# Will this change to a Trainium2 kernel pass its check?

The kernel runs 3 model parts in a row (ast, sdxl, stablelm) on the 8 cores of one Trainium2 chip. It is written with Tile and Bass and kept as a source tree under src/, which a build step joins into one file. The check builds it, runs it in the instruction-level simulator with the race detector on, and compares the outputs with a reference. The source before the change passes.

## The change

~~~diff
--- a/src/ast/attention.py
+++ b/src/ast/attention.py
@@ -9,9 +9,9 @@
 from src.common.shapes import CORES, PART, even_pieces
 from src.common.units import Attention, Unit
 def follow(env, i, cols):
-    columns = Gathered(env, f"a{i}.1", cfg.COLS)
+    columns = Gathered(env, f"a{i}.1", cfg.COLS, cfg.GATHER_WAVES)
     at = i * cfg.COLS
-    return Follow(env, env.tile("a.x")[:], env.tile(f"a{i}.n1")[:], "work0", cfg.EPS, columns.mine, columns.half, lambda k: cols.col("g_a", at + k), lambda k: cols.col("b_a", at + k))
+    return Follow(env, env.tile("a.x")[:], env.tile(f"a{i}.n1")[:], "work0", cfg.EPS, columns.mine, columns.size, lambda k: cols.col("g_a", at + k), lambda k: cols.col("b_a", at + k))
 def first(env, cols):
     ahead, x = follow(env, 0, cols), env.tile("a.x")
     with Section(env, "a0_norm") as s:
@@ -21,16 +21,16 @@
             ahead.added(at, size, s.do("dve", env.nc.vector.tensor_copy, x[:, here], env.tile("a.xin")[:, here]))
         ahead.end()
 def gather(env, i):
-    Gathered(env, f"a{i}.1", cfg.COLS).send()
+    Gathered(env, f"a{i}.1", cfg.COLS, cfg.GATHER_WAVES).send()
 def attend(env, i, cols):
-    source, weight = Gathered(env, f"a{i}.1", cfg.COLS), env.tile(f"a{i}.wqkv")
+    source, weight = Gathered(env, f"a{i}.1", cfg.COLS, cfg.GATHER_WAVES), env.tile(f"a{i}.wqkv")
     outs = [env.tile(f"a{i}.mu{u}") for u in range(3)]
     with Section(env, f"a{i}_attention") as s:
         banks = Banks(env)
         s.warm(banks.flat(3), cfg.WARM)
         made, columns = {}, [slice(j * PART, (j + 1) * PART) for j in range(3)]
         jobs = [Job(weight, columns[j], bank, lambda token, j=j: made.update({j: token})) for j, bank in enumerate((4, 6, 2))]
-        products.run(s, banks, source.group, jobs, products.halves(cfg.COLS), begun=env.stream.signal)
+        products.run(s, banks, source.group, jobs, source.rounds(), begun=env.stream.signal)
         keys = [qkv.key(s, banks, 4, part, slot, made[0], cols.col("b_k", i, part)) for slot, part in enumerate((LOW, HIGH))]
         queries = [qkv.query(s, banks, 6, part, unit, half, made[1], cols.col("b_q", i, part)) for unit, part, half in ((0, LOW, 0), (1, LOW, 1), (2, HIGH, None))]
         banks.release(4, 2, *keys)
@@ -38,8 +38,8 @@
         units = [Unit(u, slot, outs[u], (queries[u],), (keys[slot],), ()) for u, slot in enumerate((0, 0, 1))]
         work = Attention(s, banks, units)
         work.ahead(0, 0)
-        ready = qkv.value(s, banks, 2, PART, slice(0, 2), made[2], env.tile("vt0"), 7, cols.col("b_v", i))
-        work.ahead(0, 1, 2)
+        ready = qkv.value(s, banks, 2, PART, slice(0, 2), made[2], env.tile("vt0"), (6, 7), cols.col("b_v", i), lambda: work.ahead(0, 1))
+        work.ahead(0, 2)
         for unit in units:
             unit.ready_v = ready
         work.run()
--- a/src/ast/config.py
+++ b/src/ast/config.py
@@ -5,6 +5,7 @@
 WHOLE = 1
 HIDDEN = 3072 // CORES // PART
 WARM, WARM_UP, WARM_OUT, WARM_NORM, WARM_SUM = 18, 24, 6, 10, 8
+GATHER_WAVES = 3
 EPS = "eps5"
 PAIR, ALL = ("core_a", "core_b"), ("core_a", "core_b", "hbm")
 SHARDING = {
--- a/src/ast/mlp.py
+++ b/src/ast/mlp.py
@@ -9,13 +9,13 @@
 from src.common.shapes import PART
 from src.common.shares import Shares
 def follow(env, i, cols):
-    columns = Gathered(env, f"a{i}.2", cfg.COLS)
+    columns = Gathered(env, f"a{i}.2", cfg.COLS, cfg.GATHER_WAVES)
     at = i * cfg.COLS
-    return Follow(env, env.tile("a.x")[:], env.tile(f"a{i}.n2")[:], "work1", cfg.EPS, columns.mine, columns.half, lambda k: cols.col("g_m", at + k), lambda k: cols.col("b_m", at + k))
+    return Follow(env, env.tile("a.x")[:], env.tile(f"a{i}.n2")[:], "work1", cfg.EPS, columns.mine, columns.size, lambda k: cols.col("g_m", at + k), lambda k: cols.col("b_m", at + k))
 def gather(env, i):
-    Gathered(env, f"a{i}.2", cfg.COLS).send()
+    Gathered(env, f"a{i}.2", cfg.COLS, cfg.GATHER_WAVES).send()
 def forward(env, i, cols):
-    source, shares = Gathered(env, f"a{i}.2", cfg.COLS), Shares(env, f"a{i}", WAVES)
+    source, shares = Gathered(env, f"a{i}.2", cfg.COLS, cfg.GATHER_WAVES), Shares(env, f"a{i}", WAVES)
     weight = env.tile(f"a{i}.wup")
     with Section(env, f"a{i}_mlp") as s:
         banks = Banks(env)
--- a/src/ast/plan.py
+++ b/src/ast/plan.py
@@ -5,7 +5,7 @@
 from src.common.shapes import BF16, CORES, F32, HEAD, PART, SHARD
 FIRST_COLUMNS = cfg.LAYERS * 2 * cfg.COLS
 COLUMNS = cfg.LAYERS * (2 * cfg.COLS + 3 + cfg.HIDDEN)
-WAVES = (3, 3)
+WAVES = (3, 2, 1)
 def layer(i):
     a = f"a{i}"
     before, early = (("setup", "setup"), ("a0.sum", "a0.mnorm"))[i]
@@ -17,12 +17,12 @@
         Buffer(f"{a}.wup", [PART, cfg.COLS, cfg.HIDDEN * PART], BF16, mlp, f"{a}.up"),
         Buffer(f"{a}.wdown", [PART, cfg.HIDDEN, cfg.WIDTH], BF16, mlp, f"{a}.up"),
         Buffer(f"{a}.n1", [SHARD, cfg.WIDTH], BF16, before, f"{a}.norm"),
-        *gathered.buffers(f"{a}.1", cfg.COLS, SHARD, before, f"{a}.qkv", early),
+        *gathered.buffers(f"{a}.1", cfg.COLS, cfg.GATHER_WAVES, SHARD, before, f"{a}.qkv", early),
         *(Buffer(f"{a}.mu{u}", [HEAD, CORES, HALF], BF16, f"{a}.qkv", f"{a}.out") for u in range(2 * cfg.WHOLE + 1)),
         Buffer(f"{a}.mf", [HEAD, CORES, 2, HALF], BF16, f"{a}.qkv", f"{a}.out"),
         Buffer(f"{a}.ms", [HEAD, CORES, HALF], BF16, f"{a}.qkv", f"{a}.out"),
         Buffer(f"{a}.n2", [SHARD, cfg.WIDTH], BF16, f"{a}.out", f"{a}.mnorm"),
-        *gathered.buffers(f"{a}.2", cfg.COLS, SHARD, f"{a}.out", f"{a}.up", f"{a}.qkv"),
+        *gathered.buffers(f"{a}.2", cfg.COLS, cfg.GATHER_WAVES, SHARD, f"{a}.out", f"{a}.up", f"{a}.qkv"),
         Buffer(f"{a}.hid", [PART, cfg.HIDDEN, CORES * SHARD], BF16, f"{a}.up", f"{a}.up"),
         *shares.buffers(a, WAVES, f"{a}.mnorm", f"{a}.sum"),
     ]
--- a/src/common/follow.py
+++ b/src/common/follow.py
@@ -2,9 +2,9 @@
 from src.common.shapes import PART
 BANKS = ((4, 5), (6, 7))
 class Follow:
-    def __init__(self, env, x, normed, work, eps, columns, half, gain, bias, pick=slice(None)):
+    def __init__(self, env, x, normed, work, eps, columns, wave, gain, bias, pick=slice(None)):
         self.env, self.x, self.normed, self.work, self.eps = env, x, normed, work, eps
-        self.columns, self.half, self.gain, self.bias, self.pick = columns, half, gain, bias, pick
+        self.columns, self.wave, self.gain, self.bias, self.pick = columns, wave, gain, bias, pick
         self.rows, self.width = x.shape
     def begin(self, s, banks):
         self.s, self.norm = s, Norm(s, banks, self.env.tile(self.work), self.eps, self.rows)
@@ -15,10 +15,14 @@
     def end(self):
         self.norm.scale()
         blocks = self.normed.shape[1] // PART
-        halves = [range(at, min(at + self.half, blocks)) for at in range(0, blocks, self.half)]
-        applied = [self.apply(ks[0] * PART, (ks[-1] + 1) * PART) for ks in halves]
-        turned = [self.norm.turn(self.normed, ks, banks, needs) for ks, banks, needs in zip(halves, BANKS, applied)]
-        for ks, banks, (places, tokens) in zip(halves, BANKS, turned):
+        waves = [range(at, at + self.wave) for at in range(0, blocks, self.wave)]
+        applied = {}
+        for i, ks in enumerate(waves):
+            for j in (i, i + 1):
+                if j < len(waves) and j not in applied:
+                    applied[j] = self.apply(waves[j][0] * PART, (waves[j][-1] + 1) * PART)
+            banks = BANKS[i % 2]
+            places, tokens = self.norm.turn(self.normed, ks, banks, applied[i])
             self.norm.spread(ks, places, tokens, banks, self.columns, self.gain, self.bias, self.pick)
 class FollowRounded(Follow):
     def __init__(self, env, x, y, *rest, **more):
--- a/src/common/gathered.py
+++ b/src/common/gathered.py
@@ -1,28 +1,31 @@
 from src.common.arena import Buffer
 from src.common.shapes import BF16, CORES, PART
 GROUP = 4
-def buffers(tag, cols, sent, first, last, free):
-    half = [PART, cols // 2, sent]
+def buffers(tag, cols, waves, sent, first, last, free):
+    size = cols // waves
     return [
         b
-        for i in (0, 1)
+        for i in range(waves)
         for b in (
-            Buffer(f"{tag}.hs{i}", half, BF16, first, last),
-            Buffer(f"{tag}.h{i}", [PART, CORES, cols // 2, sent], BF16, free, last),
+            Buffer(f"{tag}.hs{i}", [PART, size, sent], BF16, first, last),
+            Buffer(f"{tag}.h{i}", [PART, CORES, size, sent], BF16, free, last),
         )
     ]
 class Gathered:
-    def __init__(self, env, tag, cols):
-        self.env, self.half = env, cols // 2
-        self.sent = [env.tile(f"{tag}.hs{i}") for i in (0, 1)]
-        self.every = [env.tile(f"{tag}.h{i}") for i in (0, 1)]
+    def __init__(self, env, tag, cols, waves):
+        self.env, self.size, self.waves = env, cols // waves, waves
+        assert self.size * waves == cols
+        self.sent = [env.tile(f"{tag}.hs{i}") for i in range(waves)]
+        self.every = [env.tile(f"{tag}.h{i}") for i in range(waves)]
     def mine(self, k):
-        return self.sent[k // self.half][:, k % self.half, :]
+        return self.sent[k // self.size][:, k % self.size, :]
     def send(self):
         flat = "p r k t -> p r (k t)", "p k t -> p (k t)"
         self.env.exchange.gather([(dst[:].rearrange(flat[0]), src[:].rearrange(flat[1])) for dst, src in zip(self.every, self.sent)])
+    def rounds(self):
+        return [range(at, at + self.size) for at in range(0, self.size * self.waves, self.size)]
     def tokens(self, k, cores, t=slice(None)):
-        return self.every[k // self.half][:, cores, k % self.half, t]
+        return self.every[k // self.size][:, cores, k % self.size, t]
     def group(self, k, i):
         return self.tokens(k, slice(i * GROUP, (i + 1) * GROUP))
 
--- a/src/common/mlp.py
+++ b/src/common/mlp.py
@@ -23,7 +23,7 @@
         return done
 def up(s, banks, source, depth, jobs):
     for first in range(0, len(jobs), len(PAIRS)):
-        rounds = [range(depth)] if first else products.halves(depth)
+        rounds = [range(depth)] if first else source.rounds()
         products.run(s, banks, source.group, jobs[first : first + len(PAIRS)], rounds, begun=None if first else s.env.stream.signal)
 def down(s, banks, hidden, weight, depth, shares, turn):
     env = s.env
--- a/src/common/products.py
+++ b/src/common/products.py
@@ -22,8 +22,6 @@
                     other()
             if last:
                 job.done(made)
-def halves(depth):
-    return [range(depth // 2), range(depth // 2, depth)]
 def pair(banks, bank, rows):
     return banks.view(bank, 2)[rows, :, :PIECE]
 def wide(ap):
--- a/src/common/qkv.py
+++ b/src/common/qkv.py
@@ -17,18 +17,19 @@
     if bias is None:
         return s.do("dve", env.nc.vector.tensor_scalar_mul, out, src, SCALE, needs=(made,))
     return s.do("dve", env.nc.vector.tensor_scalar, out=out, in0=src, scalar1=bias, scalar2=SCALE, op0=ALU.add, op1=ALU.mult, needs=(made,))
-def value(s, banks, bank, rows, slots, made, vt, spare, bias=None):
+def value(s, banks, bank, rows, slots, made, vt, spare, bias=None, between=lambda: None):
     env, half = s.env, TOKENS // PART // 2
     flat = evacuate(s, wide(vt[:rows, :]), pair(banks, bank, slice(0, rows)), bias, made)
     banks.release(bank, 2, flat)
-    out = banks.flat(spare)[:, : half * rows].rearrange("p (b n) -> p b n", n=rows)
+    between()
     tokens = []
-    for i in (0, 1):
+    for i, bank in enumerate(spare):
+        out = banks.flat(bank)[:, : half * rows].rearrange("p (b n) -> p b n", n=rows)
         for b in range(half):
             at = (i * half + b) * PART
-            turned = s.matmul(out[:, b, :], vt[:rows, at : at + PART], env.tile("ident")[:rows, :rows], needs=(flat, *banks.needs(spare)), mark=b == half - 1)
+            turned = s.matmul(out[:, b, :], vt[:rows, at : at + PART], env.tile("ident")[:rows, :rows], needs=(flat, *banks.needs(bank)), mark=b == half - 1)
         dst = env.tile("v")[:, i * half : (i + 1) * half, slots, :HEAD]
         tokens.append(s.do("act", env.nc.scalar.copy, dst, out.rearrange("p b (n e) -> p b n e", e=HEAD), needs=(turned,)))
-        banks.release(spare, 1, tokens[-1])
+        banks.release(bank, 1, tokens[-1])
     return tokens
 
--- a/src/common/rows.py
+++ b/src/common/rows.py
@@ -8,9 +8,10 @@
         follow.begin(s, banks)
         outs = [banks.flat(i)[:SHARD, :size] for i, (_, size) in enumerate(cuts)]
         s.warm(banks.flat(0), warm[0])
-        first = [(env.tile("ones")[:1, :SHARD], bias), *early]
         for out, (at, size) in zip(outs, cuts):
-            s.accumulate(out, [(lhs, rows[:, at : at + size]) for lhs, rows in first], stop=False, mark=False)
+            s.matmul(out, env.tile("ones")[:1, :SHARD], bias[:, at : at + size], stop=False)
+        for out, (at, size) in zip(outs, cuts):
+            s.accumulate(out, [(lhs, rows[:, at : at + size]) for lhs, rows in early], start=False, stop=False, mark=False)
         for out, (at, size) in zip(outs, cuts):
             made = s.accumulate(out, [(lhs, rows[:, at : at + size]) for lhs, rows in late], start=False)
             here = x[:, at : at + size]
--- a/src/common/units.py
+++ b/src/common/units.py
@@ -2,7 +2,7 @@
 from src.common.heads import HALF, UNIT
 from src.common.shapes import ACT, ALU, AXIS, BF16, F32, HEAD, PART, TOKENS
 BUFS = 2
-WARM = 8
+WARM = 4
 BLOCKS, CUTS = TOKENS // PART, UNIT // PART
 def buffers(first, last):
     return [
--- a/src/sdxl/attention.py
+++ b/src/sdxl/attention.py
@@ -10,12 +10,12 @@
 from src.sdxl import config as cfg, cross
 UNIT_SLOTS = (0, 0, 1, 1, 2)
 def follow(env, cols, before):
-    columns, (x, y) = Gathered(env, "s.1", cfg.COLS), before
-    return FollowRounded(env, x, y, env.tile("s.n1")[:], "work0", cfg.EPS, columns.mine, columns.half, lambda k: cols.col("g_a", k), lambda k: cols.col("b_a", k))
+    columns, (x, y) = Gathered(env, "s.1", cfg.COLS, cfg.GATHER_WAVES), before
+    return FollowRounded(env, x, y, env.tile("s.n1")[:], "work0", cfg.EPS, columns.mine, columns.size, lambda k: cols.col("g_a", k), lambda k: cols.col("b_a", k))
 def gather(env):
-    Gathered(env, "s.1", cfg.COLS).send()
+    Gathered(env, "s.1", cfg.COLS, cfg.GATHER_WAVES).send()
 def attend(env):
-    source, weight = Gathered(env, "s.1", cfg.COLS), env.tile("s.wqkv")
+    source, weight = Gathered(env, "s.1", cfg.COLS, cfg.GATHER_WAVES), env.tile("s.wqkv")
     outs = [env.tile(f"s.mu{u}") for u in range(len(UNIT_SLOTS))]
     with Section(env, "s_attention") as s:
         banks = Banks(env)
@@ -23,7 +23,7 @@
         made = {}
         def job(j, bank, rows=PART):
             return Job(weight, slice(j * PART, j * PART + rows), bank, lambda token: made.update({j: token}))
-        products.run(s, banks, source.group, [job(0, 4), job(1, 6), job(2, 2)], products.halves(cfg.COLS), begun=env.stream.signal)
+        products.run(s, banks, source.group, [job(0, 4), job(1, 6), job(2, 2)], source.rounds(), begun=env.stream.signal)
         keys = [qkv.key(s, banks, bank, part, slot, made[j]) for slot, (j, bank, part) in enumerate(((0, 4, LOW), (0, 4, HIGH), (2, 2, LOW)))]
         places = ((1, 6, LOW, 0), (1, 6, LOW, 1), (1, 6, HIGH, 0), (1, 6, HIGH, 1), (2, 2, HIGH, None))
         queries = [qkv.query(s, banks, bank, part, unit, half, made[j]) for unit, (j, bank, part, half) in enumerate(places)]
@@ -34,8 +34,8 @@
         work = Attention(s, banks, units)
         beside = iter([lambda b=b: work.ahead(0, b) for b in range(3)])
         products.run(s, banks, source.group, [job(4, 6, HEAD), job(3, 4)], [range(cfg.COLS)], beside=beside)
-        ready = qkv.value(s, banks, 6, HEAD, slice(2, 3), made[4], env.tile("vt1"), 7)
-        ready += qkv.value(s, banks, 4, PART, slice(0, 2), made[3], env.tile("vt0"), 7)
+        ready = qkv.value(s, banks, 6, HEAD, slice(2, 3), made[4], env.tile("vt1"), (7, 7))
+        ready += qkv.value(s, banks, 4, PART, slice(0, 2), made[3], env.tile("vt0"), (7, 7))
         for unit in units:
             unit.ready_v = ready
         work.run()
--- a/src/sdxl/config.py
+++ b/src/sdxl/config.py
@@ -7,6 +7,7 @@
 MINE = (WHOLE + 1) * HEAD
 HIDDEN = 5120 // CORES // PART
 WARM, WARM_UP, WARM_OUT, WARM_NORM, WARM_SUM = 18, 24, 6, 10, 8
+GATHER_WAVES = 5
 EPS = "eps5"
 PAIR, ALL = ("core_a", "core_b"), ("core_a", "core_b", "hbm")
 SHARDING = {
--- a/src/sdxl/mlp.py
+++ b/src/sdxl/mlp.py
@@ -9,12 +9,12 @@
 from src.sdxl import config as cfg
 from src.sdxl.plan import WAVES
 def follow(env, cols):
-    columns = Gathered(env, "s.2", cfg.COLS)
-    return Follow(env, env.tile("s.x")[:], env.tile("s.n2")[:], "work0", cfg.EPS, columns.mine, columns.half, lambda k: cols.col("g_m", k), lambda k: cols.col("b_m", k))
+    columns = Gathered(env, "s.2", cfg.COLS, cfg.GATHER_WAVES)
+    return Follow(env, env.tile("s.x")[:], env.tile("s.n2")[:], "work0", cfg.EPS, columns.mine, columns.size, lambda k: cols.col("g_m", k), lambda k: cols.col("b_m", k))
 def gather(env):
-    Gathered(env, "s.2", cfg.COLS).send()
+    Gathered(env, "s.2", cfg.COLS, cfg.GATHER_WAVES).send()
 def forward(env, cols):
-    source, shares = Gathered(env, "s.2", cfg.COLS), Shares(env, "s", WAVES)
+    source, shares = Gathered(env, "s.2", cfg.COLS, cfg.GATHER_WAVES), Shares(env, "s", WAVES)
     gate, lin = env.tile("s.wgate"), env.tile("s.wup")
     with Section(env, "s_mlp") as s:
         banks = Banks(env)
--- a/src/sdxl/plan.py
+++ b/src/sdxl/plan.py
@@ -4,7 +4,7 @@
 from src.common.shapes import BF16, CORES, F32, HEAD, PART, SHARD
 from src.sdxl import config as cfg
 COLUMNS = 6 * cfg.COLS + 2 * cfg.HIDDEN
-WAVES = (5, 5)
+WAVES = (4, 3, 2, 1)
 SLOTS = cfg.WHOLE + 1
 def memory():
     return [
@@ -19,7 +19,7 @@
 def cross():
     pairs = cfg.WIDTH // PART
     return [
-        Buffer("s.wcq", [PART, cfg.COLS, cfg.WIDTH], BF16, "s.qkv", "s.cross"),
+        Buffer("s.wcq", [PART, cfg.COLS, cfg.WIDTH], BF16, "a1.up", "s.cross"),
         Buffer("s.wco", [PART, cfg.COLS, cfg.WIDTH], BF16, "s.qkv", "s.cout"),
         Buffer("s.cn", [SHARD, cfg.WIDTH], BF16, "s.out", "s.cross"),
         Buffer("s.ch", [PART, cfg.COLS, SHARD], BF16, "s.out", "s.cross"),
@@ -38,21 +38,21 @@
         *cross(),
         Buffer("s.x", [SHARD, cfg.WIDTH], F32, "s.norm", "s.sum"),
         Buffer("s.wqkv", [PART, cfg.COLS, 3 * cfg.MINE], BF16, "a1.qkv", "s.qkv"),
-        Buffer("s.wof", [PART, CORES, cfg.WIDTH], BF16, "s.qkv", "s.out"),
-        Buffer("s.wos", [HEAD, CORES // 2, cfg.WIDTH], BF16, "s.qkv", "s.out"),
+        Buffer("s.wof", [PART, CORES, cfg.WIDTH], BF16, "a1.qkv", "s.out"),
+        Buffer("s.wos", [HEAD, CORES // 2, cfg.WIDTH], BF16, "a1.qkv", "s.out"),
         Buffer("s.wgate", [PART, cfg.COLS, cfg.HIDDEN * PART], BF16, "s.attn", "s.up"),
         Buffer("s.wup", [PART, cfg.COLS, cfg.HIDDEN * PART], BF16, "s.attn", "s.up"),
         Buffer("s.wdown", [PART, cfg.HIDDEN, cfg.WIDTH], BF16, "s.attn", "s.up"),
         Buffer("s.n1", [SHARD, cfg.WIDTH], BF16, "a1.sum", "s.norm"),
-        *gathered.buffers("s.1", cfg.COLS, SHARD, "a1.sum", "s.qkv", "a1.mnorm"),
+        *gathered.buffers("s.1", cfg.COLS, cfg.GATHER_WAVES, SHARD, "a1.sum", "s.qkv", "a1.mnorm"),
         *(Buffer(f"s.mu{u}", [HEAD, CORES, HALF], BF16, "s.qkv", "s.out") for u in range(2 * cfg.WHOLE + 1)),
         Buffer("s.mf", [PART, CORES, 2, HALF], BF16, "s.attn", "s.out"),
         Buffer("s.ms", [HEAD, CORES, HALF], BF16, "s.attn", "s.out"),
         Buffer("s.n2", [SHARD, cfg.WIDTH], BF16, "s.cout", "s.mnorm"),
-        *gathered.buffers("s.2", cfg.COLS, SHARD, "s.cout", "s.up", "s.cross"),
+        *gathered.buffers("s.2", cfg.COLS, cfg.GATHER_WAVES, SHARD, "s.cout", "s.up", "s.cross"),
         Buffer("s.hid", [PART, cfg.HIDDEN, CORES * SHARD], BF16, "s.up", "s.up"),
         *shares.buffers("s", WAVES, "s.mnorm", "s.sum"),
         Buffer("y1", [SHARD, cfg.WIDTH], BF16, "s.sum", "s.publish"),
-        Buffer("y1.all", [SHARD, CORES, cfg.WIDTH], BF16, "s.up", "l.out"),
+        Buffer("y1.all", [SHARD, CORES, cfg.WIDTH], BF16, "s.sum", "l.out"),
     ]
 
--- a/src/stablelm/attention.py
+++ b/src/stablelm/attention.py
@@ -8,18 +8,18 @@
 from src.stablelm.plan import EARLIEST, MEETINGS, ROWS
 from src.stablelm.project import BLOCKS, Projection
 def follow(env, cols, before):
-    columns, (x, y) = Gathered(env, "l", cfg.COLS), before
+    columns, (x, y) = Gathered(env, "l", cfg.COLS, cfg.GATHER_WAVES), before
     gain, bias = (lambda k: cols.col("g_a", k)), (lambda k: cols.col("b_a", k))
-    return FollowRounded(env, x, y, env.tile("l.n")[:], "work1", cfg.EPS, columns.mine, columns.half, gain, bias, slice(1, SHARD, 2))
+    return FollowRounded(env, x, y, env.tile("l.n")[:], "work1", cfg.EPS, columns.mine, columns.size, gain, bias, slice(1, SHARD, 2))
 def gather(env):
-    Gathered(env, "l", cfg.COLS).send()
+    Gathered(env, "l", cfg.COLS, cfg.GATHER_WAVES).send()
 def attend(env, cols):
     mixed = [env.tile(f"l.m{j}") for j in range(BLOCKS)]
     outs = [mixed[i // 2][i % 2 * HEAD : (i % 2 + 1) * HEAD, :] for i in range(cfg.HEADS)]
     with Section(env, "l_attention") as s:
         banks = Banks(env)
         s.warm(banks.flat(0), cfg.WARM)
-        work = Projection(s, banks, cols, Gathered(env, "l", cfg.COLS))
+        work = Projection(s, banks, cols, Gathered(env, "l", cfg.COLS, cfg.GATHER_WAVES))
         work.products()
         heads = Heads(s, banks, work.ready, outs)
         heads.run()
--- a/src/stablelm/config.py
+++ b/src/stablelm/config.py
@@ -7,6 +7,7 @@
 MINE = HEADS * HEAD
 TURNED = 16
 WARM = 16
+GATHER_WAVES = 4
 EPS = "eps6"
 ALL = ("core_a", "core_b", "hbm")
 SHARDING = {
--- a/src/stablelm/plan.py
+++ b/src/stablelm/plan.py
@@ -26,7 +26,7 @@
         *columns.buffers("l", COLUMNS, "l.vectors", "l.vectors", "l.qkv"),
         *tables(),
         Buffer("l.n", [SHARD, cfg.WIDTH], BF16, "s.sum", "l.norm"),
-        *gathered.buffers("l", cfg.COLS, cfg.SENT, "s.sum", "l.qkv", "s.mnorm"),
+        *gathered.buffers("l", cfg.COLS, cfg.GATHER_WAVES, cfg.SENT, "s.sum", "l.qkv", "s.down"),
         Buffer("l.wqkv", [PART, cfg.COLS, 3 * cfg.MINE], BF16, "s.up", "l.qkv"),
         Buffer("l.wo", [PART, cfg.COLS, cfg.MINE], BF16, "s.up", "l.out"),
         *(Buffer(f"l.flat{i}", [PART, cfg.TOKENS], BF16, "l.qkv", "l.qkv") for i in range(4)),
~~~

## Review

Nothing has been printed yet beyond the change itself, which regroups the gathers into waves, moves buffer lifetimes and splits the value turn over banks. Which files make up the source tree, so that the bank and section code can be located?

~~~text
$ wc -l src/*
    1 src/NAME
   57 src/ast/attention.py
   21 src/ast/config.py
   30 src/ast/layer.py
   33 src/ast/mlp.py
   40 src/ast/plan.py
   46 src/ast/weights.py
  206 src/build.py
   52 src/common/arena.py
   19 src/common/banks.py
   26 src/common/columns.py
   24 src/common/consts.py
   14 src/common/env.py
   18 src/common/exchange.py
   49 src/common/follow.py
   27 src/common/gathered.py
   42 src/common/heads.py
   20 src/common/matmul.py
   42 src/common/mlp.py
   46 src/common/norm.py
   30 src/common/products.py
    4 src/common/project.py
   33 src/common/qkv.py
   19 src/common/rows.py
   70 src/common/section.py
   18 src/common/shapes.py
   54 src/common/shares.py
   32 src/common/softmax.py
   18 src/common/stream.py
  100 src/common/units.py
   48 src/main.py
   16 src/schedule.py
   54 src/sdxl/attention.py
   19 src/sdxl/config.py
   82 src/sdxl/cross.py
   35 src/sdxl/layer.py
   29 src/sdxl/memory.py
   33 src/sdxl/mlp.py
   57 src/sdxl/plan.py
   36 src/sdxl/weights.py
   50 src/stablelm/attention.py
   79 src/stablelm/causal.py
   15 src/stablelm/config.py
   15 src/stablelm/layer.py
   39 src/stablelm/plan.py
   50 src/stablelm/project.py
   45 src/stablelm/rotary.py
   19 src/stablelm/weights.py
 1912 total
~~~

The listing shows 48 small files, with src/common/section.py at 70 lines. Which waits, marks and defaults do matmul, accumulate and do in src/common/section.py set, as the value turn uses them?

~~~text
$ cat -n src/common/section.py | sed -n '1,70p'
1	ENGINES = ("pe", "act", "dve", "pool")
2	class Token:
3	    def __init__(self, engine, value):
4	        self.engine, self.value = engine, value
5	class Semaphores:
6	    def __init__(self, env, sets=2):
7	        self.sets = [{e: env.tc.alloc_semaphore(f"section{i}_{e}") for e in ENGINES} for i in range(sets)]
8	        self.turn = 0
9	    def take(self):
10	        self.turn += 1
11	        return self.sets[self.turn % len(self.sets)]
12	class Section:
13	    def __init__(self, env, name):
14	        self.env, self.name, self.sems = env, name, env.semaphores.take()
15	        nc = env.nc
16	        self.queues = {"pe": nc.tensor, "act": nc.scalar, "dve": nc.vector, "pool": nc.gpsimd}
17	        self.count, self.seen, self.tiles = dict.fromkeys(ENGINES, 0), {}, {}
18	        self.last = {e: {} for e in ENGINES}
19	        self.open = {e: set() for e in ENGINES}
20	    def __enter__(self):
21	        self.done = {}
22	        self.body = self.env.tc.tile_critical(name=self.name, done=self.done)
23	        self.body.__enter__()
24	        return self
25	    def __exit__(self, *error):
26	        assert error[0] or not any(self.open.values()), f"{self.name}: the last matmul does not count"
27	        for engine in ENGINES:
28	            for name, value in self.last[engine].items():
29	                self.done.setdefault((self.sems[engine], value), []).append(self.tiles[name][:])
30	            if self.count[engine]:
31	                self.done.setdefault((self.sems[engine], self.count[engine]), [])
32	        return self.body.__exit__(*error)
33	    def need(self, engine, *tokens):
34	        for token in tokens:
35	            if token is not None and self.seen.get((engine, token.engine), 0) < token.value:
36	                self.queues[engine].wait_ge(self.sems[token.engine], token.value)
37	                self.seen[engine, token.engine] = token.value
38	    def touch(self, engine, aps):
39	        for ap in aps:
40	            name = getattr(getattr(ap, "tensor", None), "name", None)
41	            if name in self.env.arena.by_tensor:
42	                self.tiles[name] = self.env.arena.by_tensor[name]
43	                self.open[engine].add(name)
44	    def mark(self, engine, instruction):
45	        instruction.then_inc(self.sems[engine], 1)
46	        self.count[engine] += 1
47	        for name in self.open[engine]:
48	            self.last[engine][name] = self.count[engine]
49	        self.open[engine].clear()
50	        return Token(engine, self.count[engine])
51	    def do(self, engine, call, *args, needs=(), **kwargs):
52	        if engine == "pool" and self.count[engine]:
53	            needs = (*needs, Token(engine, self.count[engine]))
54	        self.need(engine, *needs)
55	        self.touch(engine, (*args, *kwargs.values()))
56	        return self.mark(engine, call(*args, **kwargs))
57	    def matmul(self, out, lhs, rhs, start=True, stop=True, needs=(), mark=False):
58	        self.need("pe", *needs)
59	        self.touch("pe", (out, lhs, rhs))
60	        instruction = self.env.nc.tensor.matmul(out, lhsT=lhs, rhs=rhs, start=start, stop=stop)
61	        return self.mark("pe", instruction) if mark else None
62	    def accumulate(self, out, pairs, needs=(), start=True, stop=True, mark=True):
63	        last, token = len(pairs) - 1, None
64	        for i, (lhs, rhs) in enumerate(pairs):
65	            token = self.matmul(out, lhs, rhs, start and i == 0, stop and i == last, needs if i == 0 else (), mark and i == last)
66	        return token
67	    def warm(self, out, count):
68	        zeros = self.env.tile("zeros")
69	        for i in range(count):
70	            self.matmul(out, zeros[:, : out.shape[0]], zeros[:, : out.shape[1]], mark=i == count - 1)
~~~

Within a Section waits are explicit tokens, and a section's tiles are handed to Tile through done. The changed Follow.end reuses BANKS every second wave, a possible overwrite of unread banks. What do turn and spread in src/common/norm.py wait for, and do they release the banks?

~~~text
$ cat -n src/common/norm.py | sed -n '1,46p'
1	from src.common.shapes import ACT, ALU, PART
2	STAT = 6
3	MEAN, VAR, RSTD = 48, 49, 50
4	WORK = 64
5	class Norm:
6	    def __init__(self, s, banks, work, eps, rows):
7	        self.s, self.env, self.banks, self.work, self.eps, self.rows, self.count = s, s.env, banks, work, eps, rows, 0
8	    def one(self, column):
9	        return self.work[: self.rows, column : column + 1]
10	    def slot(self):
11	        self.count += 1
12	        return self.work[: self.rows, (self.count - 1) * STAT : self.count * STAT]
13	    def stats(self, view, *needs):
14	        self.last = self.s.do("dve", self.env.nc.vector.bn_stats, out=self.slot(), in_=view, needs=needs)
15	    def again(self, index):
16	        src = self.work[: self.rows, index * STAT : (index + 1) * STAT]
17	        self.last = self.s.do("dve", self.env.nc.vector.tensor_copy, self.slot(), src, needs=(self.last,))
18	    def scale(self):
19	        s, nc = self.s, self.env.nc
20	        stats = self.work[: self.rows, : self.count * STAT].rearrange("p (n s) -> p n s", s=STAT)
21	        both = s.do("dve", nc.vector.bn_aggr, out=self.work[: self.rows, MEAN : MEAN + 2], in_=stats, needs=(self.last,))
22	        log = s.do("act", nc.scalar.activation, self.one(RSTD), self.one(VAR), ACT.Ln, bias=self.env.tile(self.eps)[: self.rows, :], needs=(both,))
23	        self.ready = s.do("act", nc.scalar.activation, self.one(RSTD), self.one(RSTD), ACT.Exp, scale=-0.5, needs=(log,))
24	    def apply(self, out, view):
25	        nc = self.env.nc
26	        return self.s.do("dve", nc.vector.tensor_scalar, out=out, in0=view, scalar1=self.one(MEAN), scalar2=self.one(RSTD), op0=ALU.subtract, op1=ALU.mult, needs=(self.ready,))
27	    def turn(self, normed, ks, banks, needs):
28	        ident, places, tokens = self.env.tile("ident"), {}, [None, None]
29	        for i, k in enumerate(ks):
30	            out = self.banks.flat(banks[i % 2])[:, i // 2 * self.rows : (i // 2 + 1) * self.rows]
31	            places[k] = out
32	            last = i >= len(ks) - 2
33	            token = self.s.matmul(out, normed[:, k * PART : (k + 1) * PART], ident[: self.rows, : self.rows], needs=(*needs, *self.banks.needs(banks[i % 2])), mark=last)
34	            if last:
35	                tokens[i % 2] = token
36	        return places, tokens
37	    def spread(self, ks, places, tokens, banks, out, gain, bias, pick):
38	        s, nc, done = self.s, self.env.nc, [None, None]
39	        for i, k in enumerate(ks):
40	            src, needs = places[k][:, pick], (tokens[i % 2],)
41	            if i % 2:
42	                done[1] = s.do("act", nc.scalar.activation, out(k), src, ACT.Identity, bias=bias(k), scale=gain(k), needs=needs)
43	            else:
44	                done[0] = s.do("dve", nc.vector.tensor_scalar, out=out(k), in0=src, scalar1=gain(k), scalar2=bias(k), op0=ALU.mult, op1=ALU.add, needs=needs)
45	        for bank, token in zip(banks, done):
46	            self.banks.release(bank, 1, token)
~~~

Norm.turn waits for banks.needs and spread releases each bank with its last reader's token, so wave 2 is covered if the release is kept. Lines 27 to 46 work for waves of two or four blocks. What else do Follow's apply and FollowRounded do, and what do they return as needs?

~~~text
$ cat -n src/common/follow.py | sed -n '1,49p'
1	from src.common.norm import Norm
2	from src.common.shapes import PART
3	BANKS = ((4, 5), (6, 7))
4	class Follow:
5	    def __init__(self, env, x, normed, work, eps, columns, half, gain, bias, pick=slice(None)):
6	        self.env, self.x, self.normed, self.work, self.eps = env, x, normed, work, eps
7	        self.columns, self.half, self.gain, self.bias, self.pick = columns, half, gain, bias, pick
8	        self.rows, self.width = x.shape
9	    def begin(self, s, banks):
10	        self.s, self.norm = s, Norm(s, banks, self.env.tile(self.work), self.eps, self.rows)
11	    def added(self, at, size, token):
12	        self.norm.stats(self.x[:, at : at + size], token)
13	    def apply(self, at, end):
14	        return [self.norm.apply(self.normed[:, at:end], self.x[:, at:end])]
15	    def end(self):
16	        self.norm.scale()
17	        blocks = self.normed.shape[1] // PART
18	        halves = [range(at, min(at + self.half, blocks)) for at in range(0, blocks, self.half)]
19	        applied = [self.apply(ks[0] * PART, (ks[-1] + 1) * PART) for ks in halves]
20	        turned = [self.norm.turn(self.normed, ks, banks, needs) for ks, banks, needs in zip(halves, BANKS, applied)]
21	        for ks, banks, (places, tokens) in zip(halves, BANKS, turned):
22	            self.norm.spread(ks, places, tokens, banks, self.columns, self.gain, self.bias, self.pick)
23	class FollowRounded(Follow):
24	    def __init__(self, env, x, y, *rest, **more):
25	        super().__init__(env, x, *rest, **more)
26	        self.y, self.pieces = y, []
27	    def added(self, at, size, token):
28	        here = self.y[:, at : at + size]
29	        rounded = self.s.do("act", self.env.nc.scalar.copy, here, self.x[:, at : at + size], needs=(token,))
30	        self.norm.stats(here, rounded)
31	        self.pieces.append((at, size))
32	    def apply(self, at, end):
33	        tokens = []
34	        if at < self.width:
35	            stop = min(end, self.width)
36	            tokens.append(self.norm.apply(self.normed[:, at:stop], self.y[:, at:stop]))
37	            self.first = self.first or tokens[0]
38	        if end > self.width:
39	            start, out = max(at, self.width), self.env.nc.vector.tensor_copy
40	            tokens.append(self.s.do("dve", out, self.normed[:, start:end], self.normed[:, start - self.width : end - self.width], needs=(self.first,)))
41	        return tokens
42	    def end(self):
43	        self.first, repeated = None, self.normed.shape[1] - self.width
44	        for i, (at, size) in enumerate(self.pieces):
45	            if at + size <= repeated:
46	                self.norm.again(i)
47	            elif at < repeated:
48	                self.norm.stats(self.y[:, at:repeated])
49	        super().end()
~~~

FollowRounded.apply waits only for self.first when it copies, yet the later copy falls after a spread that waited for the turn of the earlier wave. Shares move from two equal waves to unequal ones. How does src/common/shares.py size, send and add the waves?

~~~text
$ cat -n src/common/shares.py | sed -n '1,54p'
1	from src.common.arena import Buffer
2	from src.common.banks import Banks
3	from src.common.section import Section
4	from src.common.shapes import ALU, BF16, CORES, PART, SHARD
5	PER_BANK = 4
6	def buffers(tag, waves, first, last):
7	    return [
8	        b
9	        for i, n in enumerate(waves)
10	        for b in (
11	            Buffer(f"{tag}.part{i}", [PART, CORES, n, SHARD], BF16, first, last),
12	            Buffer(f"{tag}.shares{i}", [PART, CORES * n * SHARD], BF16, first, last),
13	        )
14	    ]
15	class Shares:
16	    def __init__(self, env, tag, waves):
17	        self.env, self.tag, self.waves = env, tag, waves
18	        self.parts = [env.tile(f"{tag}.part{i}") for i in range(len(waves))]
19	        self.shares = [env.tile(f"{tag}.shares{i}") for i in range(len(waves))]
20	    def part(self, c):
21	        for tile, n in zip(self.parts, self.waves):
22	            if c < n:
23	                return tile[:, :, c, :]
24	            c -= n
25	    def wave(self, c):
26	        return next(i for i in range(len(self.waves)) if c < sum(self.waves[: i + 1]))
27	    def send(self):
28	        flat, waves = "p s c t -> p s (c t)", []
29	        for dst, src in zip(self.shares, self.parts):
30	            waves.append([(dst[:].rearrange("p (s f) -> p s f", s=CORES), src[:].rearrange(flat))])
31	        self.env.exchange.swap(waves)
32	    def add(self, x, bias, follow, warm):
33	        env = self.env
34	        with Section(env, f"{self.tag}_sum") as s:
35	            banks, at, bank = Banks(env), 0, 0
36	            follow.begin(s, banks)
37	            s.warm(banks.flat(0), warm[0])
38	            for tile, n in zip(self.shares, self.waves):
39	                for first in range(0, n, PER_BANK):
40	                    count = min(PER_BANK, n - first)
41	                    width = count * PART
42	                    out, here = banks.flat(bank)[:, :width], x[:, at : at + width]
43	                    s.matmul(out, env.tile("ones")[:1, :], bias[:, at : at + width], stop=False)
44	                    for j in range(count):
45	                        starts = [(r * n + first + j) * SHARD for r in (CORES - 1, *range(CORES - 1))]
46	                        pairs = [(tile[:, start : min(start + PART, tile.shape[1])], env.tile("ident")[:]) for start in starts]
47	                        for i, (lhs, rhs) in enumerate(pairs):
48	                            last = i == CORES - 1 and j == count - 1
49	                            made = s.matmul(out[: lhs.shape[1], j * PART : (j + 1) * PART], lhs, rhs, False, last, mark=last)
50	                    token = s.do("dve", env.nc.vector.tensor_tensor, out=here, in0=here, in1=out[:SHARD], op=ALU.add, needs=(made,))
51	                    follow.added(at, width, token)
52	                    at, bank = at + width, bank + 1
53	            s.warm(banks.flat(7), warm[1])
54	            follow.end()
~~~

Shares.add starts each bank with the bias matmul over 128 columns of ones, takes one bank per at most four blocks, and so fits waves of 4, 3, 2 and 1. Does the down projection in src/common/mlp.py write and signal the parts with assumptions about equal waves?

~~~text
$ cat -n src/common/mlp.py | sed -n '1,42p'
1	from src.common import products
2	from src.common.products import Job, pair, wide
3	from src.common.shapes import ACT, ALU, PART, SHARD
4	PAIRS = (0, 2, 4, 6)
5	class Hidden:
6	    def __init__(self, s, banks, tile):
7	        self.s, self.env, self.banks, self.tile, self.ready = s, s.env, banks, tile, {}
8	    def block(self, m):
9	        return wide(self.tile[:, m, :])
10	    def gelu(self, m, bank, bias):
11	        def done(made):
12	            token = self.s.do("act", self.env.nc.scalar.activation, self.block(m), pair(self.banks, bank, slice(0, PART)), ACT.Gelu_apprx_tanh, bias=bias, needs=(made,))
13	            self.ready[m] = (token,)
14	            self.banks.release(bank, 2, token)
15	        return done
16	    def gate(self, m, bank, bias):
17	        def done(made):
18	            here, nc = self.block(m), self.env.nc
19	            needs = (made, *self.ready[m])
20	            token = self.s.do("dve", nc.vector.scalar_tensor_tensor, out=here, in0=pair(self.banks, bank, slice(0, PART)), scalar=bias, in1=here, op0=ALU.add, op1=ALU.mult, needs=needs)
21	            self.ready[m] = (token,)
22	            self.banks.release(bank, 2, token)
23	        return done
24	def up(s, banks, source, depth, jobs):
25	    for first in range(0, len(jobs), len(PAIRS)):
26	        rounds = [range(depth)] if first else products.halves(depth)
27	        products.run(s, banks, source.group, jobs[first : first + len(PAIRS)], rounds, begun=None if first else s.env.stream.signal)
28	def down(s, banks, hidden, weight, depth, shares, turn):
29	    env = s.env
30	    env.nc.scalar.preload_act_table_set(SOFTMAX_TABLE)
31	    def moving(k, i):
32	        return hidden.tile[:, k, i * products.PIECE : (i + 1) * products.PIECE]
33	    for c in range(sum(shares.waves)):
34	        bank = PAIRS[(turn + c) % len(PAIRS)]
35	        dst = shares.part(c).rearrange("p (i s) t -> p i s t", i=2)
36	        def done(made, bank=bank, dst=dst, c=c):
37	            src = pair(banks, bank, slice(0, PART)).rearrange("p i (s t) -> p i s t", t=SHARD)
38	            engine, copy = (("dve", env.nc.vector.tensor_copy), ("act", env.nc.scalar.copy))[c % 2]
39	            token = s.do(engine, copy, dst, src, needs=(made,))
40	            banks.release(bank, 2, token)
41	        products.run(s, banks, moving, [Job(weight, slice(c * PART, (c + 1) * PART), bank, done)], [range(depth)], lambda k: hidden.ready[k])
42	SOFTMAX_TABLE = "natural_log_exp_and_others"
~~~

The down projection takes its bank from the running block number and its part from shares.part, so unequal waves do not change it. Next is the value turn moved to banks 6 and 7. Which release covers banks 6 and 7 in src/ast/attention.py?

~~~text
$ cat -n src/ast/attention.py | sed -n '22,57p'
22	        ahead.end()
23	def gather(env, i):
24	    Gathered(env, f"a{i}.1", cfg.COLS).send()
25	def attend(env, i, cols):
26	    source, weight = Gathered(env, f"a{i}.1", cfg.COLS), env.tile(f"a{i}.wqkv")
27	    outs = [env.tile(f"a{i}.mu{u}") for u in range(3)]
28	    with Section(env, f"a{i}_attention") as s:
29	        banks = Banks(env)
30	        s.warm(banks.flat(3), cfg.WARM)
31	        made, columns = {}, [slice(j * PART, (j + 1) * PART) for j in range(3)]
32	        jobs = [Job(weight, columns[j], bank, lambda token, j=j: made.update({j: token})) for j, bank in enumerate((4, 6, 2))]
33	        products.run(s, banks, source.group, jobs, products.halves(cfg.COLS), begun=env.stream.signal)
34	        keys = [qkv.key(s, banks, 4, part, slot, made[0], cols.col("b_k", i, part)) for slot, part in enumerate((LOW, HIGH))]
35	        queries = [qkv.query(s, banks, 6, part, unit, half, made[1], cols.col("b_q", i, part)) for unit, part, half in ((0, LOW, 0), (1, LOW, 1), (2, HIGH, None))]
36	        banks.release(4, 2, *keys)
37	        banks.release(6, 2, *queries)
38	        units = [Unit(u, slot, outs[u], (queries[u],), (keys[slot],), ()) for u, slot in enumerate((0, 0, 1))]
39	        work = Attention(s, banks, units)
40	        work.ahead(0, 0)
41	        ready = qkv.value(s, banks, 2, PART, slice(0, 2), made[2], env.tile("vt0"), 7, cols.col("b_v", i))
42	        work.ahead(0, 1, 2)
43	        for unit in units:
44	            unit.ready_v = ready
45	        work.run()
46	def send(env, i):
47	    outs = [env.tile(f"a{i}.mu{u}") for u in range(3)]
48	    whole, middle = env.tile(f"a{i}.mf"), env.tile(f"a{i}.ms")
49	    env.exchange.swap([[(whole[:, :, h, :], outs[h][:]) for h in (0, 1)], [(middle[:], outs[2][:])]])
50	def out(env, i, cols):
51	    heads.clear_maxima(env)
52	    whole = env.tile(f"a{i}.mf")[:].rearrange("e r h t -> e r (h t)")
53	    middle = env.tile(f"a{i}.ms")[:].rearrange("e (j h) t -> e j (h t)", h=2)
54	    wof, wos = env.tile(f"a{i}.wof"), env.tile(f"a{i}.wos")
55	    early = [(whole[:, r, :], wof[:, r, :]) for r in range(CORES)]
56	    late = [(middle[:, j, :], wos[:, j, :]) for j in range(CORES // 2)]
57	    rows.project(env, f"a{i}_out", env.tile("a.x")[:], early, late, env.tile("a.bo")[:, i, :], mlp.follow(env, i, cols), warm=(cfg.WARM_OUT, cfg.WARM_NORM))
~~~

The release of banks 6 and 7 in src/ast/attention.py is by queries. The value turn and the interleaved work.ahead remain. In src/common/units.py, which banks and waits do ahead and the score work use, and what does WARM write?

~~~text
$ cat -n src/common/units.py | sed -n '1,79p'
1	from src.common.arena import Buffer
2	from src.common.heads import HALF, UNIT
3	from src.common.shapes import ACT, ALU, AXIS, BF16, F32, HEAD, PART, TOKENS
4	BUFS = 2
5	WARM = 8
6	BLOCKS, CUTS = TOKENS // PART, UNIT // PART
7	def buffers(first, last):
8	    return [
9	        b
10	        for i in range(BUFS)
11	        for b in (
12	            Buffer(f"weights{i}", [PART, BLOCKS, UNIT], BF16, first, last),
13	            Buffer(f"rinv{i}", [HEAD, UNIT], F32, first, last),
14	            Buffer(f"neg{i}", [PART, 8], BF16, first, last),
15	        )
16	    ]
17	class Unit:
18	    def __init__(self, unit, slot, out, ready_q, ready_k, ready_v):
19	        self.unit, self.slot, self.out, self.ready_q, self.ready_k, self.ready_v = unit, slot, out, ready_q, ready_k, ready_v
20	class Attention:
21	    def __init__(self, s, banks, units):
22	        self.s, self.env, self.banks, self.units = s, s.env, banks, units
23	        self.row, self.weighed, self.summed, self.mixed = {}, {}, {}, {}
24	    def work(self, name, i):
25	        return self.env.tile(f"{name}{i % BUFS}")
26	    def score(self, i, b):
27	        s, u, half, bank = self.s, self.units[i], TOKENS // 2, (CUTS * i + b) % 2 * 2
28	        q, k, out = self.env.tile("q")[:, u.unit, b * PART : (b + 1) * PART], self.env.tile("k")[:, u.slot, :], self.banks.view(bank, 2)[:, :, :half]
29	        needs = (*u.ready_q, *u.ready_k, *self.banks.needs(bank, 2))
30	        for h in (0, 1):
31	            made = s.matmul(out[:, h, :], q, k[:, h * half : (h + 1) * half], needs=needs, mark=h == 1)
32	        least = self.work("neg", i)[:, b : b + 1]
33	        self.least = s.do("dve", self.env.nc.vector.tensor_reduce, out=least, in_=out, axis=AXIS.XY, op=ALU.max, negate=True, needs=(made,))
34	        self.banks.release(bank, 2, self.least)
35	    def turn(self, i):
36	        s, env, bank = self.s, self.env, 7
37	        neg, row = self.work("neg", i), self.banks.flat(bank)[:1, :UNIT]
38	        needs = (self.least, *self.banks.needs(bank))
39	        for b in range(CUTS):
40	            turned = s.matmul(row[:, b * PART : (b + 1) * PART], neg[:, b : b + 1], env.tile("ident")[:], needs=needs, mark=b == CUTS - 1)
41	        self.row[i] = s.do("dve", env.nc.vector.tensor_copy, env.tile("q")[HEAD : HEAD + 1, self.units[i].unit, :], row, needs=(turned,))
42	        self.banks.release(bank, 1, self.row[i])
43	    def weigh(self, i, j):
44	        s, u, bank = self.s, self.units[i], 4
45	        out, k = self.banks.view(bank, 2)[:, :, :UNIT], self.env.tile("k")[:, u.slot, :]
46	        for n in (0, 1):
47	            at = (2 * j + n) * PART
48	            made = s.matmul(out[:, n, :], k[:, at : at + PART], self.env.tile("q")[:, u.unit, :], needs=(self.row[i], *self.banks.needs(bank, 2)), mark=n == 1)
49	        token = s.do("act", self.env.nc.scalar.activation, self.work("weights", i)[:, 2 * j : 2 * j + 2, :], out, ACT.Exp, needs=(made, self.summed.get(i - BUFS)))
50	        self.weighed[i, j] = token
51	        self.banks.release(bank, 2, token)
52	    def sum(self, i, j):
53	        s, u, bank = self.s, self.units[i], 6
54	        out, v, weights = self.banks.flat(bank)[:, :UNIT], self.env.tile("v"), self.work("weights", i)
55	        pairs = [(v[:, b, u.slot, :], weights[:, b, :]) for b in (2 * j, 2 * j + 1)]
56	        needs = (self.weighed[i, j], *u.ready_v, *(self.banks.needs(bank) if j == 0 else ()))
57	        self.summed[i] = s.accumulate(out, pairs, needs, j == 0, 2 * j + 2 == BLOCKS, 2 * j + 2 == BLOCKS)
58	    def log(self, i):
59	        sums, needs = self.banks.flat(6)[HEAD:, :UNIT], (self.summed[i], self.mixed.get(i - BUFS))
60	        self.logs = self.s.do("act", self.env.nc.scalar.activation, self.work("rinv", i)[:], sums, ACT.Ln, needs=needs)
61	    def invert(self, i):
62	        rinv = self.work("rinv", i)[:]
63	        self.inverse = self.s.do("act", self.env.nc.scalar.activation, rinv, rinv, ACT.Exp, scale=-1.0, needs=(self.logs,))
64	    def divide(self, i):
65	        s, by_core, bank = self.s, "p (s t) -> p s t", 6
66	        sums, inverse = (ap.rearrange(by_core, t=HALF) for ap in (self.banks.flat(bank)[:HEAD, :UNIT], self.work("rinv", i)[:]))
67	        out = self.units[i].out
68	        self.mixed[i] = s.do("dve", self.env.nc.vector.tensor_tensor, out=out[:], in0=sums, in1=inverse, op=ALU.mult, needs=(self.inverse,))
69	        self.banks.release(bank, 1, self.mixed[i], self.inverse)
70	    def ahead(self, i, *blocks):
71	        if i < len(self.units):
72	            for b in blocks:
73	                self.score(i, b)
74	    def run(self):
75	        n = len(self.units)
76	        self.s.warm(self.banks.flat(6), WARM)
77	        self.turn(0)
78	        self.ahead(1, 0, 1)
79	        for i in range(n):
~~~

src/common/units.py line 76 warms bank 6 with no needs before turn(0), while src/ast/attention.py would now copy a value half out of bank 6 on the act queue. Does src/common/banks.py make flat or needs add any wait for that warm?

~~~text
$ cat -n src/common/banks.py | sed -n '1,19p'
1	from src.common.shapes import F32, PART
2	TILES = ((0, 2), (2, 2), (4, 2), (6, 2))
3	COLUMNS = 512
4	class Banks:
5	    def __init__(self, env):
6	        self.tiles = [(first, count, env.arena.banks(first, [PART, count, COLUMNS], F32)) for first, count in TILES]
7	        self.free = [()] * 8
8	    def view(self, bank, count=1):
9	        for first, n, tile in self.tiles:
10	            if first <= bank and bank + count <= first + n:
11	                return tile[:, bank - first : bank - first + count, :]
12	        raise AssertionError((bank, count))
13	    def flat(self, bank):
14	        return self.view(bank)[:, 0, :]
15	    def needs(self, bank, count=1):
16	        return [token for i in range(bank, bank + count) for token in self.free[i]]
17	    def release(self, bank, count, *tokens):
18	        for i in range(bank, bank + count):
19	            self.free[i] = tokens
~~~

Banks.flat in src/common/banks.py is only a view and the waits come from needs, so the warm has none of its own. Do evacuate, key and query in src/common/qkv.py run on dve or act, so that some other pe wait could still cover the copy out of bank 6?

~~~text
$ cat -n src/common/qkv.py | sed -n '1,33p'
1	from src.common.gathered import GROUP
2	from src.common.heads import HALF, SCALE
3	from src.common.products import pair, wide
4	from src.common.shapes import ACT, ALU, HEAD, PART, SHARD, TOKENS
5	def key(s, banks, bank, rows, slot, made, bias=None):
6	    out = wide(s.env.tile("k")[:HEAD, slot, :])
7	    return evacuate(s, out, pair(banks, bank, rows), bias, made)
8	def evacuate(s, out, src, bias, *needs):
9	    if bias is None:
10	        return s.do("act", s.env.nc.scalar.copy, out, src, needs=needs)
11	    return s.do("act", s.env.nc.scalar.activation, out, src, ACT.Identity, bias=bias, needs=needs)
12	def query(s, banks, bank, rows, unit, half, made, bias=None):
13	    env = s.env
14	    out = env.tile("q")[:HEAD, unit, :].rearrange("p (g r t) -> p g r t", r=GROUP, t=HALF)
15	    src = pair(banks, bank, rows).rearrange("p g (r t) -> p g r t", t=SHARD)
16	    src = env.columns(src, env.odd * HALF, HALF) if half is None else src[..., half * HALF : (half + 1) * HALF]
17	    if bias is None:
18	        return s.do("dve", env.nc.vector.tensor_scalar_mul, out, src, SCALE, needs=(made,))
19	    return s.do("dve", env.nc.vector.tensor_scalar, out=out, in0=src, scalar1=bias, scalar2=SCALE, op0=ALU.add, op1=ALU.mult, needs=(made,))
20	def value(s, banks, bank, rows, slots, made, vt, spare, bias=None):
21	    env, half = s.env, TOKENS // PART // 2
22	    flat = evacuate(s, wide(vt[:rows, :]), pair(banks, bank, slice(0, rows)), bias, made)
23	    banks.release(bank, 2, flat)
24	    out = banks.flat(spare)[:, : half * rows].rearrange("p (b n) -> p b n", n=rows)
25	    tokens = []
26	    for i in (0, 1):
27	        for b in range(half):
28	            at = (i * half + b) * PART
29	            turned = s.matmul(out[:, b, :], vt[:rows, at : at + PART], env.tile("ident")[:rows, :rows], needs=(flat, *banks.needs(spare)), mark=b == half - 1)
30	        dst = env.tile("v")[:, i * half : (i + 1) * half, slots, :HEAD]
31	        tokens.append(s.do("act", env.nc.scalar.copy, dst, out.rearrange("p b (n e) -> p b n e", e=HEAD), needs=(turned,)))
32	        banks.release(spare, 1, tokens[-1])
33	    return tokens
~~~

The evacuation runs on act and queries on dve, so the printed lines give pe no token of the act copy from bank 6 before the warm; that hazard likely fires. The PSUM rule of the detector and the full memory sum were not shown and stay open. Does the check report the unguarded warm on bank 6 as a race?

## Verdict

1. The change cuts gathers into waves, starts buffers at other stages, and turns ast values through banks 6 and 7 instead of 7 twice.
2. Follow: wave 2 reuses banks 4 and 5, but norm.py line 33 waits for the releases of line 46. The copy of src/common/follow.py line 40 waits for the first apply.
3. Shares.add (shares.py lines 38-52) and mlp.down (mlp.py lines 33-41) take unequal waves.
4. Memory: s.wof and s.wos start at a1.qkv, s.wcq at a1.up. The arena total was not worked out; open.
5. Value turn, weighing most: the copy of the first half reads bank 6 on act (qkv.py line 31). Then pe turns into bank 7 (released by queries), scores block 2 on bank 0 (waiting for a dve token older than the turn), and run warms bank 6 (units.py line 76). Section.warm has no needs. Before, both copies read bank 7, whose next writer, turn(0), waits for banks.needs. Now pe holds no token of that act copy, so zeros may overwrite bank 6 while it is read: data race, likely in a0_attention first.

Forecast: data race.

## The check

~~~text
tile_stack_ast_sdxl_stablelm.py: 46 modules, 1763 lines
E   concourse.bass_interp.WorkerRaceCondition: Worker process crashed during simulation: 1 (exit code 1), 2 (exit code 1), 3 (exit code 1), 4 (exit code 1), 5 (exit code 1), 6 (exit code 1), 7 (exit code 1), 8 (exit code 1)
E   Worker 1 raised bass_rust.PsumBankConflict: PSUM bank conflict (core 0): PE WRITE(bank6_250) and the earlier Activation READ(bank6_250) both use PSUM bank 6, partitions 0-31, and nothing orders them: the earlier instruction is Activation instruction #9 and engine PE is only synchronized with Activation instructions through #8. Two engines may not access one 2048-byte PSUM bank within the same 32-partition quadrant at the same time, reads included and whether or not their bytes overlap (here partitions 0-127 on Activation and 0-127 on PE): the bank is one single-ported RAM per partition and the hardware does not arbitrate. On trn2 the NEFF runs to completion and NRT reports TRAINIUM_NC_ERROR_TYPE_PSUM_COLLISION (NRT_EXEC_COMPLETED_WITH_ERR, code 1004), a colliding read can return corrupted data and a colliding Activation or DVE write is mostly dropped; measured for every pairing of a PE write, an Activation read or write and a DVE read or write in one block, clean across quadrants and across banks. Order the two with a semaphore wait, or put them on different banks. (neuron-cc's s
E   Prior Instruction I-334 : ACT TensorCopy wait:S[section0_pe]>=7 out=[dt.bfloat16@v_110_set:[[3072, 128], [512, 3], [128, 2], [1, 64]]] in=[dt.float32@bank6_250_set:[[1024, 128], [1, 384]]]  update:S[section0_act]++1 layer=timed_kernel/a0.qkv
E   Current Instruction I-345 :  PE Matmult out=[dt.float32@bank6_250_set:[[1024, 128], [1, 512]]] in=[dt.bfloat16@zeros_124_set:[[512, 128], [1, 512]], dt.bfloat16@zeros_124_set:[[512, 128], [1, 128]]] start_tensor_calc=True stop_tensor_calc=True tile_size=(128, 128) tile_position=(0, 0)  layer=timed_kernel/a0.qkv
E   Prior READ AP: PhysicalAccessPattern(ap=[[1024, 128], [1, 384]], offset=0, dtype=dt.float32, dynamic_ap_info=None, memref='bank6_250', memsetref='bank6_250_set', shape_register=None, bass_ap=None)
E   Current WRITE AP: PhysicalAccessPattern(ap=[[1024, 128], [1, 512]], offset=0, dtype=dt.float32, dynamic_ap_info=None, memref='bank6_250', memsetref='bank6_250_set', shape_register=None, bass_ap=None)
E   Prior Instruction Traceback:
E     File "test_sim_stack_ast_sdxl_stablelm.py", line 1161, in test_tile_stack_ast_sdxl_stablelm
E       _rtest()
E     File "test_sim_stack_ast_sdxl_stablelm.py", line 867, in test_tile_stack_ast_sdxl_stablelm
E       _ret = tile_stack_ast_sdxl_stablelm_kernel(tc, ins, outs)
E     File "src/main.py:48, in tile_stack_ast_sdxl_stablelm_kernel
E       schedule__run(env, work, [*ast_layer__loads(env), *sdxl_layer__loads(env), *stablelm_layer__loads(env)])
E     File "src/schedule.py:13, in schedule__run
E       work[stage]()
E     File "src/ast/layer.py:18, in <lambda>
E       work[f"a{i}.{name}"] = lambda i=i, stage=stage: stage(env, i, cols)
E     File "src/ast/attention.py:41, in ast_attention__attend
E       ready = common_qkv__value(s, banks, 2, common_shapes__PART, slice(0, 2), made[2], env.tile("vt0"), (6, 7), cols.col("b_v", i), lambda: work.ahead(0, 1))
E     File "src/common/qkv.py:32, in common_qkv__value
E       tokens.append(s.do("act", env.nc.scalar.copy, dst, out.rearrange("p b (n e) -> p b n e", e=common_shapes__HEAD), needs=(turned,)))
E     File "src/common/section.py:56, in do
E       return self.mark(engine, call(*args, **kwargs))
E   Current Instruction Traceback:
E     File "test_sim_stack_ast_sdxl_stablelm.py", line 1161, in test_tile_stack_ast_sdxl_stablelm
E       _rtest()
E     File "test_sim_stack_ast_sdxl_stablelm.py", line 867, in test_tile_stack_ast_sdxl_stablelm
E       _ret = tile_stack_ast_sdxl_stablelm_kernel(tc, ins, outs)
E     File "src/main.py:48, in tile_stack_ast_sdxl_stablelm_kernel
E       schedule__run(env, work, [*ast_layer__loads(env), *sdxl_layer__loads(env), *stablelm_layer__loads(env)])
E     File "src/schedule.py:13, in schedule__run
E       work[stage]()
E     File "src/ast/layer.py:18, in <lambda>
E       work[f"a{i}.{name}"] = lambda i=i, stage=stage: stage(env, i, cols)
E     File "src/ast/attention.py:45, in ast_attention__attend
E       work.run()
E     File "src/common/units.py:76, in run
E       self.s.warm(self.banks.flat(6), common_units__WARM)
E     File "src/common/section.py:70, in warm
E       self.matmul(out, zeros[:, : out.shape[0]], zeros[:, : out.shape[1]], mark=i == count - 1)
E     File "src/common/section.py:60, in matmul
E       instruction = self.env.nc.tensor.matmul(out, lhsT=lhs, rhs=rhs, start=start, stop=stop)
E   (The other workers' errors are in this exception's `raised`, and on stderr.)
1 failed
~~~

## Finding the cause

The detector names the pe write to bank 6 at src/common/units.py line 76 and the earlier act read from src/common/qkv.py line 32, with pe synchronised with act only through 8. Which banks do the rest of run use after the warm, so that a bank that pe has already been cleared for can be chosen?

~~~text
$ cat -n src/common/units.py | sed -n '70,100p'
70	    def ahead(self, i, *blocks):
71	        if i < len(self.units):
72	            for b in blocks:
73	                self.score(i, b)
74	    def run(self):
75	        n = len(self.units)
76	        self.s.warm(self.banks.flat(6), WARM)
77	        self.turn(0)
78	        self.ahead(1, 0, 1)
79	        for i in range(n):
80	            self.weigh(i, 0)
81	            self.ahead(i + 1, 2)
82	            if i:
83	                self.sum(i - 1, 1)
84	                self.sum(i - 1, 2)
85	                self.log(i - 1)
86	            self.weigh(i, 1)
87	            if i + 1 < n:
88	                self.turn(i + 1)
89	            self.ahead(i + 2, 0)
90	            if i:
91	                self.invert(i - 1)
92	                self.divide(i - 1)
93	            self.weigh(i, 2)
94	            self.sum(i, 0)
95	            self.ahead(i + 2, 1)
96	        self.sum(n - 1, 1)
97	        self.sum(n - 1, 2)
98	        self.log(n - 1)
99	        self.invert(n - 1)
100	        self.divide(n - 1)
~~~

After the warm, weigh takes banks 4 and 5 and sum takes 6, each with the bank's own needs. Banks 4 and 5 could carry the warm instead. In src/sdxl/attention.py, has pe waited for the last readers of banks 4 and 5 before work.run?

~~~text
$ cat -n src/sdxl/attention.py | sed -n '17,54p'
17	def attend(env):
18	    source, weight = Gathered(env, "s.1", cfg.COLS, cfg.GATHER_WAVES), env.tile("s.wqkv")
19	    outs = [env.tile(f"s.mu{u}") for u in range(len(UNIT_SLOTS))]
20	    with Section(env, "s_attention") as s:
21	        banks = Banks(env)
22	        s.warm(banks.flat(3), cfg.WARM)
23	        made = {}
24	        def job(j, bank, rows=PART):
25	            return Job(weight, slice(j * PART, j * PART + rows), bank, lambda token: made.update({j: token}))
26	        products.run(s, banks, source.group, [job(0, 4), job(1, 6), job(2, 2)], source.rounds(), begun=env.stream.signal)
27	        keys = [qkv.key(s, banks, bank, part, slot, made[j]) for slot, (j, bank, part) in enumerate(((0, 4, LOW), (0, 4, HIGH), (2, 2, LOW)))]
28	        places = ((1, 6, LOW, 0), (1, 6, LOW, 1), (1, 6, HIGH, 0), (1, 6, HIGH, 1), (2, 2, HIGH, None))
29	        queries = [qkv.query(s, banks, bank, part, unit, half, made[j]) for unit, (j, bank, part, half) in enumerate(places)]
30	        banks.release(4, 2, keys[1])
31	        banks.release(6, 2, queries[3])
32	        banks.release(2, 2, keys[2], queries[4])
33	        units = [Unit(u, slot, outs[u], (queries[u],), (keys[slot],), ()) for u, slot in enumerate(UNIT_SLOTS)]
34	        work = Attention(s, banks, units)
35	        beside = iter([lambda b=b: work.ahead(0, b) for b in range(3)])
36	        products.run(s, banks, source.group, [job(4, 6, HEAD), job(3, 4)], [range(cfg.COLS)], beside=beside)
37	        ready = qkv.value(s, banks, 6, HEAD, slice(2, 3), made[4], env.tile("vt1"), (7, 7))
38	        ready += qkv.value(s, banks, 4, PART, slice(0, 2), made[3], env.tile("vt0"), (7, 7))
39	        for unit in units:
40	            unit.ready_v = ready
41	        work.run()
42	def send(env):
43	    outs = [env.tile(f"s.mu{u}") for u in range(len(UNIT_SLOTS))]
44	    whole, middle = env.tile("s.mf"), env.tile("s.ms")
45	    places = [(whole[part, :, half, :], outs[2 * i + half][:]) for i, part in enumerate((LOW, HIGH)) for half in (0, 1)]
46	    env.exchange.swap([places, [(middle[:], outs[4][:])]])
47	def out(env, cols):
48	    heads.clear_maxima(env)
49	    whole = env.tile("s.mf")[:].rearrange("e r h t -> e r (h t)")
50	    middle = env.tile("s.ms")[:].rearrange("e (j h) t -> e j (h t)", h=2)
51	    wof, wos = env.tile("s.wof"), env.tile("s.wos")
52	    early = [(whole[:, r, :], wof[:, r, :]) for r in range(CORES)]
53	    late = [(middle[:, j, :], wos[:, j, :]) for j in range(CORES // 2)]
54	    rows.project(env, "s_out", env.tile("s.x")[:], early, late, env.tile("s.bo")[:], cross.follow(env, cols), warm=(cfg.WARM_OUT, cfg.WARM_NORM))
~~~

In run the next writers after the warm are turn(0) on bank 7, the scores of ahead(1, 0, 1) on banks 0 to 3 and then weigh on banks 4 and 5, each with needs. Is Attention from units built anywhere in src/ besides the ast and sdxl attention files?

~~~text
$ grep -rnE 'Attention\(|units import|\.warm\(' src
src/sdxl/mlp.py:21:        s.warm(banks.flat(0), cfg.WARM_UP)
src/sdxl/attention.py:9:from src.common.units import Attention, Unit
src/sdxl/attention.py:22:        s.warm(banks.flat(3), cfg.WARM)
src/sdxl/attention.py:34:        work = Attention(s, banks, units)
src/common/units.py:76:        self.s.warm(self.banks.flat(6), WARM)
src/common/shares.py:37:            s.warm(banks.flat(0), warm[0])
src/common/shares.py:53:            s.warm(banks.flat(7), warm[1])
src/common/rows.py:10:        s.warm(banks.flat(0), warm[0])
src/common/rows.py:19:        s.warm(banks.flat(7), warm[1])
src/ast/mlp.py:22:        s.warm(banks.flat(0), cfg.WARM_UP)
src/ast/attention.py:10:from src.common.units import Attention, Unit
src/ast/attention.py:30:        s.warm(banks.flat(3), cfg.WARM)
src/ast/attention.py:39:        work = Attention(s, banks, units)
src/stablelm/attention.py:21:        s.warm(banks.flat(0), cfg.WARM)
~~~

The sdxl value turn waits for the evacuation of banks 4 and 5, the only two Attention users in src/ are the ast and sdxl files, and in ast the evacuation of banks 2 and 3 follows the key copies on act. Does the check pass once the warm writes bank 4?

The message names the pe matmul of src/common/units.py line 76, a warm on bank 6, against act instruction 9, the copy of src/common/qkv.py line 32 that reads bank 6. Section.warm passes no needs. The change turned the first value half into bank 6 by giving (6, 7) in src/ast/attention.py line 41; before it, both halves used bank 7 and the next writer, turn(0), waits for banks.needs. Before the warm, pe had waited for act only through 8, the evacuation that the value matmuls need, so nothing ordered the copy. Bank 4 was last read by the key copies, which precede that evacuation on act; in sdxl the second value call waits for its evacuation of banks 4 and 5.

~~~diff
--- a/src/common/units.py
+++ b/src/common/units.py
@@ -73,7 +73,7 @@
                 self.score(i, b)
     def run(self):
         n = len(self.units)
-        self.s.warm(self.banks.flat(6), WARM)
+        self.s.warm(self.banks.flat(4), WARM)
         self.turn(0)
         self.ahead(1, 0, 1)
         for i in range(n):
~~~

The check likely passes: the warm then writes a bank whose readers pe has waited for, weigh rewrites it later on the same engine, and sum waits for the copy out of bank 6 through banks.needs. A further fault in a later stage is less likely.

~~~text
tile_stack_ast_sdxl_stablelm.py: 46 modules, 1763 lines
Relative error of output 0 in the simulator: 3.862e-03
Relative error of output 1 in the simulator: 4.693e-03
Relative error of output 2 in the simulator: 4.713e-03
1 passed
~~~

## Why

In src/ast/attention.py line 41 the change gave qkv.value the banks (6, 7), so the first act copy at src/common/qkv.py line 32 read bank 6. Attention.run in src/common/units.py line 76 then warmed bank 6 on pe through Section.warm, which passes no needs. The first run stopped in a0.qkv with a PsumBankConflict: the copy was Activation instruction 9, and pe was synchronized only through 8. With line 76 alone changed to warm bank 4, the check passed.

In these runs, the warm of Attention.run, which passes no needs, held where pe had already waited for a token at or after the last read of the warmed bank, and failed where the copy out of that bank came after the last act token pe had waited for.

Read before the verdict: src/common/section.py:1-70, src/common/norm.py:1-46, src/common/follow.py:1-49, src/common/shares.py:1-54, src/common/mlp.py:1-42, src/ast/attention.py:22-57, src/common/units.py:1-79, src/common/banks.py:1-19, src/common/qkv.py:1-33.
